# Will this change to a Trainium2 kernel pass its check?

The kernel runs 3 model parts in a row (internlm, longf, tinymoe) on the 8 cores of one Trainium2 chip. It is written with Tile and Bass and kept as a source tree under src/, which a build step joins into one file. The check builds it, runs it in the instruction-level simulator with the race detector on, and compares the outputs with a reference. The source before the change passes.

## The change

~~~diff
--- a/src/common/program.py
+++ b/src/common/program.py
@@ -13,7 +13,7 @@
         self.flips = Banks(self.arena, [0, 1])
         self.spread = Banks(self.arena, [2, 3, 4, 5])
         self.pairs = Banks(self.arena, [2, 3])
-        self.wide = Banks(self.arena, [2, 3, 4, 5], width=2)
+        self.wide = Banks(self.arena, [4, 5, 0, 1], width=2)
         self.turns = Banks(self.arena, [5, 4])
         self.mixes = Banks(self.arena, [5])
         self.heads = Banks(self.arena, [7, 6])
--- a/src/common/softmax.py
+++ b/src/common/softmax.py
@@ -3,7 +3,10 @@
     for n, score in enumerate(scores):
         low, bias, total = (small[:, m, n : n + 1] for m in range(3))
         nc.vector.reduce_max(low, score, axis=FREE, negate=True)
-        nc.vector.tensor_single_scalar(bias, low, scale, ALU.mult)
+        if scale == 1.0:
+            bias = low
+        else:
+            nc.vector.tensor_single_scalar(bias, low, scale, ALU.mult)
         nc.scalar.activation(weights[n], score, FN.Exp, bias=bias, scale=scale, accum_out=total)
 def normalize(nc, weights, small):
     for n, tile in enumerate(weights):
--- a/src/internlm/attention.py
+++ b/src/internlm/attention.py
@@ -4,6 +4,7 @@
 from src.common.types import BF16, F32, P
 from src.internlm.config import HEAD, QUERIES, SCALE, TILES
 BANK_TILES = 4
+LATER = (0, TILES - 1)
 def score(k, plan, i, g):
     ring = (k.pairs if i else k.parts) if i < BANK_TILES else k.wide
     out = ring.take("score", [P, i + 1, P], F32)
@@ -30,12 +31,12 @@
     count = i + 1
     turned = plan.weightsT.take()
     for g, engine in enumerate(engines):
-        bank = (k.flips if count == TILES else k.turns).take("turn", [P, count, P], BF16)
+        bank = (k.flips if i in LATER else k.turns).take("turn", [P, count, P], BF16)
         flip(k.nc, bank, [plan.weighted[i][g][:, j, :] for j in range(count)], k.consts.ident)
         copy(k.nc, engine, turned[:, :count, g, :], bank[:])
     plan.weighted[i] = turned
 def mix_values(k, plan, i):
-    out = (k.sums if i == TILES - 1 else k.mixes).take("mix", [HEAD, QUERIES, P], F32)
+    out = (k.sums if i in LATER else k.mixes).take("mix", [HEAD, QUERIES, P], F32)
     chain(k.nc, out[:], [(plan.v[:, j, :], plan.weighted[i][:, j]) for j in range(i + 1)])
     plan.mixed[i] = plan.mix.take()
     copy(k.nc, "act", plan.mixed[i][:], out[:])
--- a/src/longf/attention.py
+++ b/src/longf/attention.py
@@ -3,7 +3,7 @@
 from src.common.pe import chain, flip
 from src.common.softmax import softmax
 from src.common.types import BF16, CORES, F32, P
-from src.longf.config import HEAD, HEADS, NEAR, NEAR_TILES, SCALE, TILES
+from src.longf.config import HEAD, HEADS, NEAR, NEAR_TILES, TILES
 @dataclass(frozen=True)
 class Group:
     queries: slice
@@ -23,18 +23,17 @@
     out = k.scores.take("score2", [group.count, width], F32)
     mine = slice(h * HEAD, (h + 1) * HEAD)
     keys = plan.qkT[mine, 1, group.keys[0] * P : (group.keys[-1] + 1) * P]
-    k.nc.tensor.matmul(out[:], lhsT=plan.qkT[mine, 0, group.queries], rhs=keys, start=True, stop=False)
-    adds = masks(k, plan, group)
-    for last, (at, mask) in enumerate(adds, 1):
-        pair = (k.consts.ident[: group.count, : group.count], mask[:])
-        chain(k.nc, out[:, at : at + mask.shape[-1]], [pair], start=False, stop=last == len(adds))
+    for n, (at, mask) in enumerate(masks(k, plan, group)):
+        lhsT = k.consts.ident[: group.count, : group.count]
+        k.nc.tensor.matmul(out[:, at : at + mask.shape[-1]], lhsT=lhsT, rhs=mask[:], start=n == 0, stop=False, skip_group_check=True)
+    k.nc.tensor.matmul(out[:], lhsT=plan.qkT[mine, 0, group.queries], rhs=keys, start=False, stop=True, skip_group_check=True)
     return out
 def score_heads(k, plan, group):
     plan.scored[group] = [score(k, plan, group, h)[:] for h in range(HEADS)]
 def soften(k, plan, group):
     tiles = plan.weighted[group] = [plan.weights.take() for _ in range(HEADS)]
     flat = [t[: group.count].rearrange("t j r -> t (j r)")[:, : len(group.keys) * P] for t in tiles]
-    softmax(k.nc, flat, plan.scored[group], SCALE, plan.small.take()[: group.count])
+    softmax(k.nc, flat, plan.scored[group], 1.0, plan.small.take()[: group.count])
 def weigh(k, plan, group):
     score_heads(k, plan, group)
     soften(k, plan, group)
@@ -50,9 +49,8 @@
 def mix_values(k, plan, group, out):
     sums = k.sums.take("mix2", [P, group.count], F32)
     for h in range(HEADS):
-        at = 2 * HEADS * HEAD + h * HEAD
         turned = plan.weighted[group][h]
-        pairs = [(plan.qkv[:, key, at : at + HEAD], turned[:, n, : group.count]) for n, key in enumerate(group.keys)]
+        pairs = [(plan.v[:, key, h * HEAD : (h + 1) * HEAD], turned[:, n, : group.count]) for n, key in enumerate(group.keys)]
         chain(k.nc, sums[h * HEAD : (h + 1) * HEAD, :], pairs)
     copy(k.nc, "act", out, sums[:] if group.count == NEAR else sums[:].rearrange("e (s t) -> e s t", s=CORES))
 def owned(plan, j):
--- a/src/longf/near.py
+++ b/src/longf/near.py
@@ -65,9 +65,10 @@
         wide_chain(k, plan.near_down, pairs, False, True, [h])
         copy(k.nc, engine, part[:, HALVES[h]], plan.near_down[h][:])
     rows.scatter(link, plan.near_parts[:], part[:])
-def sum_parts(k, link, plan):
-    out = half_tiles(k, "near_sum", NEAR_OWN)
-    wide_chain(k, out, [(plan.near_owners[:], plan.near_parts[:])], True, True)
-    norm_rows(k, plan, plan.near_rows[:], out)
+def sum_parts(k, plan):
+    plan.near_sums = half_tiles(k, "near_sum", NEAR_OWN)
+    wide_chain(k, plan.near_sums, [(plan.near_owners[:], plan.near_parts[:])], True, True)
+def norm_sums(k, link, plan):
+    norm_rows(k, plan, plan.near_rows[:], plan.near_sums)
     rows.gather(link, plan.near_out_rows[:], plan.near_rows[:])
 
--- a/src/longf/plan.py
+++ b/src/longf/plan.py
@@ -1,7 +1,7 @@
 from src.common.arena import D
 from src.common.memory import BIASES, EARLY, GATHERED, LATE, WEIGHTS2, WORK, WORK_END, X_OWN, Y_ALL
 from src.common.types import BF16, CORES, F32, P
-from src.longf.config import HALF, HEADS, HIDDEN_STEPS, NEAR, NEAR_OWN, NEAR_TILES, OWN, QKV, ROWS, STEPS, TILES, TOKENS, WIDTH
+from src.longf.config import HALF, HEAD, HEADS, HIDDEN_STEPS, NEAR, NEAR_OWN, NEAR_TILES, OWN, QKV, ROWS, STEPS, TILES, TOKENS, WIDTH
 class Plan:
     def __init__(self, k):
         a = k.arena
@@ -21,7 +21,7 @@
         self.weights = s.ring("weights2", [P, 3, P], BF16, 4, "attn2-crit2")
         self.weightsT = s.ring("weights2T", [P, 3, P], BF16, 4, "attn2-crit2")
         self.small = s.ring("small2", [P, 4, HEADS], F32, 4, "attn2-crit2")
-        self.qkv = s.take("qkv2", [P, TILES, QKV], BF16, "attn2-crit2")
+        self.v = s.take("v2", [P, TILES, HEADS * HEAD], BF16, "attn2-crit2")
         self.qkT = s.take("qk2T", [P, 2, TOKENS], BF16, "attn2-crit2")
         self.near_mask = s.take("near_mask", [NEAR, NEAR_TILES * P], BF16, "attn2-crit2")
         s = k.area(WORK, WORK_END - 1760)
@@ -48,7 +48,7 @@
         s = k.area(D + 1536, D + 3520)
         self.norms = s.take("norms", [P, 2, HALF], BF16, "attn2-ffn2")
         self.params = s.take("params", [P, 2 * STEPS + 1, 8], F32, "attn2-ffn2")
-        s = k.area(WORK_END - 1760, WORK_END - 128)
+        s = k.area(WORK_END - 1760, WORK_END - 160)
         self.scratch = s.ring("scratch2", [P, 24], F32, 2, "crit2-ffn2")
     def _own(self, k):
         s = k.area(X_OWN, Y_ALL)
--- a/src/longf/qkv.py
+++ b/src/longf/qkv.py
@@ -1,15 +1,23 @@
 from src.common.evac import copy
-from src.common.pe import chain, flip
-from src.common.types import BF16, F32, P
-from src.longf.config import HEAD, HEADS, QKV, ROW_QKV, ROWS, STEPS
+from src.common.pe import chain
+from src.common.types import F32, P
+from src.longf.config import HEAD, HEADS, ROW_QKV, ROWS, SCALE, STEPS
 WIDE = HEADS * HEAD
-def project(k, plan, j):
-    out = k.sums.take("qkv2", [P, QKV], F32)
-    bias = (k.consts.row(ROW_QKV, ROWS, P), plan.rows[:, 0:QKV])
-    chain(k.nc, out[:], [bias, *((plan.flipped[j][:, s, :], plan.w_qkv[:, s, :]) for s in range(STEPS))])
-    copy(k.nc, "act", plan.qkv[:, j, :], out[:])
-def flip_heads(k, plan, j):
-    bank = k.flips.take("flip", [P, 2, P], BF16)
-    flip(k.nc, bank, [plan.qkv[:, j, n * WIDE : (n + 1) * WIDE] for n in range(2)], k.consts.ident)
-    copy(k.nc, "dve", plan.qkT[:, :, j * P : (j + 1) * P], bank[:])
+QUERY, KEY, VALUE = range(3)
+def columns(which):
+    return slice(which * WIDE, (which + 1) * WIDE)
+def project(k, plan, j, *parts):
+    out, ones = k.sums.take("qkv2", [P, len(parts), P], F32), k.consts.row(ROW_QKV, ROWS, P)
+    for n, which in enumerate(parts):
+        bias, w = plan.rows[:, columns(which)], plan.w_qkv[:, :, columns(which)]
+        steps = [(plan.flipped[j][:, s, :], w[:, s, :]) for s in range(STEPS)]
+        pairs = [(ones, bias), *steps] if which == VALUE else [(bias, ones), *((w, xT) for xT, w in steps)]
+        chain(k.nc, out[:, n, :], pairs)
+    for n, which in enumerate(parts):
+        if which == VALUE:
+            copy(k.nc, "act", plan.v[:, j, :], out[:, n, :])
+        elif which == KEY:
+            copy(k.nc, "dve", plan.qkT[:, KEY, j * P : (j + 1) * P], out[:, n, :])
+        else:
+            k.nc.scalar.mul(plan.qkT[:, QUERY, j * P : (j + 1) * P], out[:, n, :], SCALE)
 
--- a/src/longf/tokens.py
+++ b/src/longf/tokens.py
@@ -6,7 +6,9 @@
     return before.y_near[FIRST_TILE + j][:]
 def flip_tokens(k, plan, before, j):
     plan.flipped[j] = plan.xT.take() if j < TILES - 1 else plan.last_xT
-    bank = k.flips.take("flip", [P, STEPS, P], BF16)
-    flip(k.nc, bank, cut(rows_of(before, j)), k.consts.ident)
-    copy(k.nc, "act" if j == TILES - 1 else "dve", plan.flipped[j][:], bank[:])
+    blocks, half = cut(rows_of(before, j)), STEPS // 2
+    for h, engine in enumerate(("dve", "act")):
+        bank, mine = k.flips.take("flip", [P, half, P], BF16), slice(h * half, (h + 1) * half)
+        flip(k.nc, bank, blocks[mine], k.consts.ident)
+        copy(k.nc, engine, plan.flipped[j][:, mine, :], bank[:])
 
--- a/src/schedule.py
+++ b/src/schedule.py
@@ -111,7 +111,8 @@
             lambda: near.lift(k, p),
             lambda: near.begin_lower(k, p),
             lambda: near.lower(k, self.link, p),
-            lambda: near.sum_parts(k, self.link, p),
+            lambda: near.sum_parts(k, p),
+            lambda: near.norm_sums(k, self.link, p),
         )
         near_attention = (
             lambda: attention2.score_heads(k, p, group),
@@ -140,8 +141,7 @@
             "flip_rows": lambda: params2.flip_rows(k, p),
             "spread_norm": lambda n: own.spread_norm(k, p, n),
             "flip2": lambda j: tokens2.flip_tokens(k, p, self.one, j),
-            "project2": lambda j: qkv2.project(k, p, j),
-            "flip_heads2": lambda j: qkv2.flip_heads(k, p, j),
+            "project2": lambda j, *parts: qkv2.project(k, p, j, *parts or (qkv2.KEY, qkv2.QUERY, qkv2.VALUE)),
             "links": lambda n: (own_links, last_links)[n](),
             "load_heads": lambda: self.load(loads2.head_loads(k, p, self.pool_core)),
             "load_biases": lambda: self.load(loads2.bias_loads(k, p, self.core)),
@@ -185,8 +185,9 @@
             "load_small": lambda: self.load(loads3.small_loads(k, p)),
             "load_lift": lambda x, *which: self.load(loads3.lift_loads(k, p, x, which or (0, 1))),
             "load_lower": lambda x: self.load(loads3.lower_loads(k, p, x)),
-            "widen_gain": lambda: k.nc.scalar.copy(p.gain[:], p.gain_raw[:]),
+            "merge_gains": lambda: tokens3.merge_gains(k, p, self.two),
             "flip3": lambda: tokens3.flip_tokens(k, p, self.two),
+            "keep3": lambda: tokens3.keep_tokens(k, p, self.two),
             "scales": lambda: tokens3.scales(k, p),
             "factors": lambda: tokens3.factors(k, p),
             "lift": lift,
--- a/src/score.py
+++ b/src/score.py
@@ -43,7 +43,6 @@
 near_consts = step("near_consts")
 flip2 = step("flip2")
 project2 = step("project2")
-flip_heads2 = step("flip_heads2")
 links = step("links")
 load_own = step("load_own")
 weigh2 = step("weigh2")
@@ -66,7 +65,8 @@
 load_small = step("load_small")
 flip_rows = step("flip_rows")
 scales = step("scales")
-widen_gain = step("widen_gain")
+merge_gains = step("merge_gains")
+keep3 = step("keep3")
 flip3 = step("flip3")
 factors = step("factors")
 lift = step("lift")
@@ -87,27 +87,26 @@
     square(4, 1), add_squares(4), mix(3), q(4, 0), near_part(3), q(4, 1), raise_heads(4), turn(4),
 )
 CROSSING = (
-    near_sum(1), q(0, 0), near_sum(2), q(0, 1), raise_query(), near_sum(3), wake(16), mark_sent(1), load_lift(1, 1, after=1),
-    load_lift(0, 1),
-    flip_heads(4), score(4), flip2(0), begin_weights(4), project2(0), flip2(1), flip_heads2(0), project2(1), wake(8), flip_heads2(1), flip2(2),
-    project2(2), mark(2), hold_sends(2), heads(1), flip_heads2(2), wake(6),
+    near_sum(1), wake(10), near_sum(2), wake(10), near_sum(3), wake(10), mark_sent(1), load_lift(1, 1, after=1), load_lift(0, 1),
+    flip2(0), project2(0), flip2(1), project2(1), wake(4), flip2(2), project2(2, 1, 2), mark(2), hold_sends(2), heads(1),
 )
 LONGF = (
     near_attend(0), near_attend(1), near(0), wake(16), near_attend(2), near_attend(3), heads(2), mark_sent(3),
     load_lift(0, 0, after=3), load_lower(0), load_small(),
-    end_weights(4), flip_weights(4), flip_rows(), mix(4), wake(16),
-    near(1), near_part(4, "act", "act"), far_out(1), near(2), near(3), near(4), far_copy(1), wake(8), near(5), near(6), heads(3),
-    near_sum(4), far_out(2), wake(8),
-    near(7), heads(4), mark_sent(4), load_lift(2, 1, after=4), load_lift(2, 0), far_copy(2), turn_query(), far_out(3), far_copy(3), flip2(3),
-    project2(3), flip_query(), weigh2(0), flip_heads2(3), score(0), widen_gain(),
+    flip_heads(4), score(4), project2(2, 0), q(0, 0), begin_weights(4), q(0, 1), raise_query(), flip_rows(),
+    near(1), far_out(1), near(2), near(3), far_copy(1), near(4), wake(8), near(5), near(6), heads(3),
+    end_weights(4), far_out(2), far_copy(2), flip_weights(4), wake(8), mix(4),
+    near(7), near_part(4, "act", "act"), near(8), heads(4), mark_sent(4), load_lift(2, 1, after=4), load_lift(2, 0),
+    merge_gains(), turn_query(), far_out(3), far_copy(3), weigh2(0), flip_query(), wake(8),
 )
 TINYMOE = (
-    flip3(), begin_weights(0), weigh2(1), flip_weights2(0), lift(0, 0), mix2(0), end_weights(0), lift(0, 1), flip_weights2(1), weigh2(2),
-    flip_weights(0), lift(0, 2), mix2(1), mix(0), heads(0), weigh2(3), lift(0, 3), flip_weights2(2), far_out(4), far_copy(4), mix2(2),
-    flip_weights2(3), mix2(3), load_own(), links(0), own(0), near_part(0), load_lower(1), load_lift(3),
-    load_lower(2), lift(1, 0), scales(), lift(1, 1), far_out(0), lift(1, 2), far_copy(0), factors(), gate(0), lift(1, 3), gate(1),
-    spread_norm(0), spread_norm(1), first_sum(), lower(0), lift(2, 0), lift(2, 1), own(1), lift(2, 2), lift(2, 3), own(2), mark_sent(6),
-    load_lift(4, after=6), load_lower(3), load_lower(4), gate(2), lower(1), expert(3), own_lift(0), own_lift(1), own_lift(2),
+    flip3(), keep3(), lift(0, 0), flip_weights2(0), mix2(0), weigh2(1), lift(0, 1), near_sum(4), score(0), lift(0, 2), begin_weights(0),
+    flip_weights2(1), mix2(1), lift(0, 3), end_weights(0), scales(), lift(1, 0), flip_weights(0), factors(), lift(1, 1), mix(0), heads(0),
+    gate(0), flip2(3), far_out(4), far_copy(4), project2(3), lift(1, 2), weigh2(2), lift(1, 3), weigh2(3), gate(1), flip_weights2(2),
+    flip_weights2(3), mix2(2), mix2(3), load_own(), links(0), own(0), near_part(0), load_lower(1), load_lift(3),
+    load_lower(2), far_out(0), far_copy(0), lift(2, 0), lift(2, 1),
+    spread_norm(0), spread_norm(1), first_sum(), lower(0), lift(2, 2), lift(2, 3), own(1), gate(2), lower(1), own(2), mark_sent(6),
+    load_lift(4, after=6), load_lower(3), load_lower(4), expert(3), own_lift(0), own_lift(1), own_lift(2),
     own_lower(0), own_lower(1), own_lower(2), own(3), own_lower(3), own_lower(4), own_lower(5), own(4), links(1), send_far(),
     store_near(1, 2, 3, 4), store_far(), expert(4), own(5), lower(4), finish(0), own(6), own(7), finish(1), finish(2),
 )
--- a/src/tinymoe/experts.py
+++ b/src/tinymoe/experts.py
@@ -1,11 +1,12 @@
 from src.common.pe import chain
 from src.common.types import ALU, F32, FN, P
 from src.tinymoe.config import BANK_COLUMNS, EXPERTS, HIDDEN_STEPS, SOURCE_WIDTH, STEPS, TOKENS, WIDTH
+from src.tinymoe.tokens import ORDER
 def lift_banks(k, count=2):
     return [k.lifts.take("lift", [P, HIDDEN_STEPS, TOKENS], F32) for _ in range(count)]
 def lift_matrix(k, plan, w, bank, steps):
     for f in steps:
-        last = chain(k.nc, bank[:, f, :], [(w[:, s, f * P : (f + 1) * P], plan.hT[:, s, :]) for s in range(STEPS)])
+        last = chain(k.nc, bank[:, f, :], [(w[:, s, f * P : (f + 1) * P], plan.hT[:, s, :]) for s in ORDER])
     return last
 def lift(k, plan, x, quarter, sums):
     which, half = divmod(quarter, 2)
--- a/src/tinymoe/plan.py
+++ b/src/tinymoe/plan.py
@@ -33,9 +33,9 @@
         self.yT = d.take("yT", [P, source, TOKENS], BF16, "moe-moe2")
         self.squares = d.take("squares", [P, source, TOKENS], BF16, "moe")
         self.hidden = k.area(D, D + 1536).ring("hidden3", [P, HIDDEN_STEPS, TOKENS], BF16, 2, "moe-moe2")
-        s = k.area(WORK_END - 128, WORK_END)
+        s = k.area(WORK_END - 160, WORK_END)
         self.gain_raw = s.take("gain3", [P, STEPS // 2, 2], BF16, "attn2-moe2")
-        self.gain = s.take("gain3_wide", [P, STEPS // 2, 2], F32, "attn2-moe2")
+        self.merged = s.take("merged", [P, 2, STEPS], F32, "attn2-moe2")
         self.gates = s.take("gates", [TOKENS, EXPERTS], BF16, "attn2-moe2")
         s = k.area(D + 28_672, D + 36_864)
         self.parts = s.take("parts3", [TOKENS, CORES, COLUMNS], BF16, "ffn2-out")
--- a/src/tinymoe/tokens.py
+++ b/src/tinymoe/tokens.py
@@ -1,20 +1,31 @@
-from src.common.evac import scaled
 from src.common.norms import scale_and_shift
 from src.common.pe import chain, flip
 from src.common.types import ALU, BF16, F32, FN, P
+from src.longf.config import NORMS, ROW_NORMS
 from src.longf.params import norm_of, pair_columns
 from src.tinymoe.config import EPS, EXPERTS, SOURCE_WIDTH, STEPS, TOKENS
 SOURCE_STEPS = SOURCE_WIDTH // P
+ORDER = [n + at for n in range(SOURCE_STEPS) for at in range(0, STEPS, SOURCE_STEPS)]
+def merge_gains(k, plan, before):
+    for which in range(2):
+        row = ROW_NORMS + NORMS.index(("g_m", "b_m")[which])
+        source = before.params[:, SOURCE_STEPS : 2 * SOURCE_STEPS, row]
+        for at in range(0, STEPS, SOURCE_STEPS):
+            gain = plan.gain_raw[:].rearrange("p s b -> p (s b)")[:, at : at + SOURCE_STEPS]
+            k.nc.vector.tensor_tensor(plan.merged[:, which, at : at + SOURCE_STEPS], source, gain, ALU.mult)
 def flip_tokens(k, plan, before):
-    for b, engine in enumerate(("act", "dve")):
-        bank, mine = k.flips.take("flip", [P, SOURCE_STEPS // 2, TOKENS], BF16), range(b, SOURCE_STEPS, 2)
-        flip(k.nc, bank, [before.near_out_rows[:, pair_columns(n)] for n in mine], k.consts.ident)
-        for n in mine:
-            gain, bias = norm_of(before, "m", n, pairs=True)
-            scale_and_shift(k.nc, engine, plan.yT[:, n, :], bank[:, n // 2, :], gain, bias)
-    for n in range(STEPS):
-        engine = "act" if n % 4 == 3 else "dve"
-        scaled(k.nc, engine, plan.hT[:, n, :], plan.yT[:, n % SOURCE_STEPS, :], plan.gain[:, n // 2, n % 2 : n % 2 + 1])
+    plan.banks = []
+    for b in range(2):
+        bank = k.flips.take("flip", [P, SOURCE_STEPS // 2, TOKENS], BF16)
+        flip(k.nc, bank, [before.near_out_rows[:, pair_columns(n)] for n in range(b, SOURCE_STEPS, 2)], k.consts.ident)
+        plan.banks.append(bank)
+    for n in ORDER:
+        gain, bias = (plan.merged[:, which, n : n + 1] for which in range(2))
+        scale_and_shift(k.nc, ("dve", "act")[n % 2], plan.hT[:, n, :], plan.banks[n % 2][:, n % SOURCE_STEPS // 2, :], gain, bias)
+def keep_tokens(k, plan, before):
+    for n in range(SOURCE_STEPS):
+        gain, bias = norm_of(before, "m", n, pairs=True)
+        scale_and_shift(k.nc, ("dve", "act")[n % 2], plan.yT[:, n, :], plan.banks[n % 2][:, n // 2, :], gain, bias)
 def scales(k, plan):
     nc = k.nc
     nc.scalar.activation(plan.squares[:], plan.yT[:], FN.Square)
~~~

## Review

The diff moves the ring wide in src/common/program.py from banks 2 to 5 to banks 4, 5, 0 and 1 with width 2, and it sends turn and mix tiles of internlm tile 0 to other rings. Which PSUM banks does each ring of Program cover?

~~~text
$ cat -n src/common/program.py | sed -n '1,60p'
1	from src.common.arena import END, SMALL, Area, Arena, Banks
2	from src.common.consts import Consts
3	from src.common.order import Marks
4	from src.common.stream import Stream
5	CONSTANTS_END = SMALL + 1376
6	class Program:
7	    def __init__(self, tc, ins, outs, stack):
8	        self.tc, self.nc, self.ins, self.outs = tc, tc.nc, ins, outs
9	        self.arena = Arena(tc, stack)
10	        self.consts = Consts(self.nc, Area(self.arena, SMALL, CONSTANTS_END))
11	        self.marks = Marks(tc)
12	        self.stream = Stream(tc, self.marks)
13	        self.flips = Banks(self.arena, [0, 1])
14	        self.spread = Banks(self.arena, [2, 3, 4, 5])
15	        self.pairs = Banks(self.arena, [2, 3])
16	        self.wide = Banks(self.arena, [2, 3, 4, 5], width=2)
17	        self.turns = Banks(self.arena, [5, 4])
18	        self.mixes = Banks(self.arena, [5])
19	        self.heads = Banks(self.arena, [7, 6])
20	        self.parts = Banks(self.arena, [4, 5])
21	        self.far = Banks(self.arena, [6, 7])
22	        self.near = Banks(self.arena, [2, 3])
23	        self.scores = Banks(self.arena, [4, 5, 0, 1, 0, 1, 0, 1, 0, 1])
24	        self.sums = Banks(self.arena, [6, 7])
25	        self.lifts = Banks(self.arena, [2, 3, 4, 5])
26	        self.lone = Banks(self.arena, [0])
27	        self.own = Banks(self.arena, [0, 4, 5])
28	    def area(self, start=CONSTANTS_END, end=END):
29	        return Area(self.arena, start, end)
~~~

Banks are drawn from one arena, and flips, scores, lone, own, turns, parts and mixes overlap banks 0, 1, 4 and 5; those lines did not show how sharing is ordered. From the import on line 1, what does Banks.take do with the width argument, and which release or wait guards two tiles of different rings in one bank?

~~~text
$ cat -n src/common/arena.py | sed -n '1,80p'
1	from math import prod
2	from src.common.types import BYTES
3	SLOT = 36_864
4	A, B, C, D = (n * SLOT for n in range(4))
5	SMALL = 4 * SLOT
6	END = 212_800
7	BANK = 2048
8	PHASES = ("load", "attn1", "proj1", "attn2", "crit2", "ffn2", "moe", "moe2", "out")
9	def size_of(shape, dtype):
10	    return -(-prod(shape[1:]) * BYTES[dtype] // 32) * 32
11	class Arena:
12	    def __init__(self, tc, stack):
13	        self.pool = stack.enter_context(tc.sbuf_pool(name="arena", bufs=1))
14	        self.banks = stack.enter_context(tc.psum_pool(name="banks", bufs=1))
15	        self.spots = []
16	        self.count = 0
17	    def fresh(self, name):
18	        self.count += 1
19	        return f"{name}_{self.count}"
20	    def claim(self, name, at, size, life):
21	        first, last = (PHASES.index(x) for x in (life.split("-") * 2)[:2])
22	        assert at % 32 == 0 and at + size <= END, (name, at, size)
23	        for other, lo, hi, since, until in self.spots:
24	            clash = at < hi and lo < at + size and first <= until and since <= last
25	            assert not clash, f"{name} and {other} share bytes"
26	        self.spots.append((name, at, at + size, first, last))
27	    def put(self, name, shape, dtype, at):
28	        label = self.fresh(name)
29	        return self.pool.tile(list(shape), dtype, name=label, tag=label, offset=at)
30	    def sbuf(self, name, shape, dtype, at, life):
31	        self.claim(name, at, size_of(shape, dtype), life)
32	        return self.put(name, shape, dtype, at)
33	    def psum(self, name, shape, dtype, bank):
34	        assert bank + -(-prod(shape[1:]) * BYTES[dtype] // BANK) <= 8, name
35	        label = self.fresh(name)
36	        return self.banks.tile(list(shape), dtype, name=label, tag=label, offset=bank * BANK)
37	class Area:
38	    def __init__(self, arena, start, end):
39	        self.arena, self.at, self.end = arena, start, end
40	    def _room(self, name, shape, dtype, count=1):
41	        at = self.at
42	        self.at += size_of(shape, dtype) * count
43	        assert self.at <= self.end, f"{name} ends at {self.at}, past {self.end}"
44	        return at
45	    def take(self, name, shape, dtype, life):
46	        return self.arena.sbuf(name, shape, dtype, self._room(name, shape, dtype), life)
47	    def ring(self, name, shape, dtype, count, life):
48	        return Ring(self.arena, name, shape, dtype, self._room(name, shape, dtype, count), count, life)
49	class Banks:
50	    def __init__(self, arena, banks, width=1):
51	        self.arena, self.places, self.turn = arena, banks[::width], 0
52	    def take(self, name, shape, dtype):
53	        bank = self.places[self.turn % len(self.places)]
54	        self.turn += 1
55	        return self.arena.psum(name, shape, dtype, bank)
56	class Ring:
57	    def __init__(self, arena, name, shape, dtype, at, count, life):
58	        self.arena, self.name, self.shape, self.dtype, self.at, self.count, self.turn = arena, name, list(shape), dtype, at, count, 0
59	        self.size = size_of(shape, dtype)
60	        arena.claim(name, at, self.size * count, life)
61	    def take(self):
62	        at = self.at + self.size * (self.turn % self.count)
63	        self.turn += 1
64	        return self.arena.put(self.name, self.shape, self.dtype, at)
~~~

Banks strides the list by width when it is made (line 51), so wide now starts at banks 4 and 0; every tile is a pool tile at a fixed offset, and no wait is set in those lines. The diff splits sum_parts, so near_sums stays live until norm_sums. From that hunk, which ring does half_tiles take in src/longf/near.py, and which PSUM tiles live across several near steps?

~~~text
$ cat -n src/longf/near.py | sed -n '1,74p'
1	from src.common import rows
2	from src.common.consts import MASKED, keep
3	from src.common.evac import copy
4	from src.common.norms import row_stats, scale_and_shift, standardize
5	from src.common.pe import chain, cut, flip
6	from src.common.types import ALU, BF16, F32, FN, P
7	from src.longf.config import EPS, HALF, HIDDEN_STEPS, NEAR, NEAR_OWN, ROW_DOWN, ROW_O, ROWS, STEPS, WIDTH, WINDOW, WORKERS
8	from src.longf.params import norm_of
9	from src.longf.tokens import rows_of
10	HALVES = (slice(0, HALF), slice(HALF, WIDTH))
11	def constants(k, plan):
12	    nc = k.nc
13	    for n, pick in enumerate(plan.picks):
14	        nc.gpsimd.memset(pick[:], 1.0)
15	        keep(nc, pick[:], -2, ALU.is_equal, n * P - 1, 1, 0.0)
16	    nc.gpsimd.memset(plan.near_mask[:], 0.0)
17	    keep(nc, plan.near_mask[:], 1, ALU.is_ge, WINDOW - 1, -2, MASKED)
18	    keep(nc, plan.near_mask[:], -1, ALU.is_ge, WINDOW + 1, 2, MASKED)
19	    k.consts.spread_owners(plan.near_owners[:])
20	def half_tiles(k, name, count=NEAR):
21	    return [k.near.take(name, [count, HALF], F32) for _ in range(2)]
22	def wide_chain(k, out, pairs, start, stop, halves=(0, 1)):
23	    for h in halves:
24	        chain(k.nc, out[h][:], [(lhsT, rhs[:, HALVES[h]]) for lhsT, rhs in pairs], start=start, stop=stop)
25	def begin_projection(k, plan, before):
26	    out = plan.near_out = half_tiles(k, "near_out")
27	    bias = (k.consts.row(ROW_O, ROWS, NEAR), plan.rows[:])
28	    wide_chain(k, out, [bias, *((pick[:], rows_of(before, n)) for n, pick in enumerate(plan.picks))], True, False)
29	def end_projection(k, plan):
30	    wide_chain(k, plan.near_out, [(plan.near_mix_all[:, r, :], plan.w_o[:, r, :]) for r in range(WORKERS)], False, True)
31	def norm_rows(k, plan, out, sums):
32	    count, halves = out.shape[0], [t[:] for t in sums]
33	    scratch = plan.scratch.take()[:count]
34	    row_stats(k.nc, scratch[:, 12:14], halves, scratch[:, 0:12])
35	    standardize(k.nc, [out[:, half] for half in HALVES], halves, scratch[:, 12:14], EPS, scratch[:, 14:17], k.consts.half[:count, :])
36	def norm_mid(k, plan):
37	    plan.near_mid = plan.near_wide.take()
38	    norm_rows(k, plan, plan.near_mid[:], plan.near_out)
39	def flip_mid(k, plan):
40	    for h, engine in enumerate(("act", "dve")):
41	        bank = k.flips.take("flip", [P, STEPS // 2, NEAR], BF16)
42	        flip(k.nc, bank, cut(plan.near_mid[:, HALVES[h]]), k.consts.ident)
43	        for n in range(STEPS // 2):
44	            s = h * STEPS // 2 + n
45	            gain, bias = norm_of(plan, "a", s)
46	            scale_and_shift(k.nc, engine, plan.near_midT[:, s, :], bank[:, n, :], gain, bias)
47	def lift(k, plan):
48	    bank = k.sums.take("near_hidden", [P, HIDDEN_STEPS, NEAR], F32)
49	    ones = k.consts.ident[0:HIDDEN_STEPS, 0:HIDDEN_STEPS].unsqueeze(2).to_broadcast([HIDDEN_STEPS, HIDDEN_STEPS, NEAR])
50	    k.nc.tensor.matmul(bank[:], lhsT=plan.b_up[:], rhs=ones, start=True, stop=False)
51	    for f in range(HIDDEN_STEPS):
52	        pairs = [(plan.w_up[:, s, f * P : (f + 1) * P], plan.near_midT[:, s, :]) for s in range(STEPS)]
53	        chain(k.nc, bank[:, f, :], pairs, start=False, stop=f == HIDDEN_STEPS - 1)
54	    k.nc.scalar.activation(plan.near_hidden[:], bank[:], FN.Gelu_apprx_tanh)
55	def begin_lower(k, plan):
56	    out = plan.near_down = half_tiles(k, "near_down")
57	    wide_chain(k, out, [(k.consts.row(ROW_DOWN, ROWS, NEAR, k.consts.eighth), plan.rows[:])], True, False)
58	    for s in range(STEPS):
59	        h, n = divmod(s, STEPS // 2)
60	        chain(k.nc, out[h][:, n * P : (n + 1) * P], [(plan.near_midT[:, s, :], k.consts.eighth[:])], start=False, stop=False)
61	def lower(k, link, plan):
62	    pairs = [(plan.near_hidden[:, f, :], plan.w_down[:, f, :]) for f in range(HIDDEN_STEPS)]
63	    part = plan.near_wide.take()
64	    for h, engine in enumerate(("act", "dve")):
65	        wide_chain(k, plan.near_down, pairs, False, True, [h])
66	        copy(k.nc, engine, part[:, HALVES[h]], plan.near_down[h][:])
67	    rows.scatter(link, plan.near_parts[:], part[:])
68	def sum_parts(k, link, plan):
69	    out = half_tiles(k, "near_sum", NEAR_OWN)
70	    wide_chain(k, out, [(plan.near_owners[:], plan.near_parts[:])], True, True)
71	    norm_rows(k, plan, plan.near_rows[:], out)
72	    rows.gather(link, plan.near_out_rows[:], plan.near_rows[:])
~~~

The hunks of src/score.py reorder CROSSING, LONGF and TINYMOE, and near(7), near_part(4), near(8) now follow each other. What do wake, hold_sends and mark mean in src/score.py?

~~~text
$ cat -n src/score.py | sed -n '1,80p'
1	from typing import NamedTuple
2	class Step(NamedTuple):
3	    name: str
4	    numbers: tuple
5	    after: int | None
6	def step(name):
7	    return lambda *numbers, after=None: Step(name, numbers, after)
8	stats = step("stats")
9	square = step("square")
10	add_squares = step("add_squares")
11	flip = step("flip")
12	spread_gain = step("spread_gain")
13	score = step("score")
14	scale = step("scale")
15	load_w_o = step("load_w_o")
16	kv = step("kv")
17	q = step("q")
18	raise_heads = step("raise_heads")
19	raise_key = step("raise_key")
20	raise_query = step("raise_query")
21	turn = step("turn")
22	turn_key = step("turn_key")
23	turn_query = step("turn_query")
24	flip_heads = step("flip_heads")
25	flip_key = step("flip_key")
26	flip_query = step("flip_query")
27	weigh = step("weigh")
28	flip_weights = step("flip_weights")
29	begin_weights = step("begin_weights")
30	end_weights = step("end_weights")
31	mix = step("mix")
32	near_part = step("near_part")
33	near_sum = step("near_sum")
34	heads = step("heads")
35	far_out = step("far_out")
36	far_copy = step("far_copy")
37	first_sum = step("first_sum")
38	load_far = step("load_far")
39	send_far = step("send_far")
40	store_near = step("store_near")
41	store_far = step("store_far")
42	late_consts = step("late_consts")
43	near_consts = step("near_consts")
44	flip2 = step("flip2")
45	project2 = step("project2")
46	flip_heads2 = step("flip_heads2")
47	links = step("links")
48	load_own = step("load_own")
49	weigh2 = step("weigh2")
50	flip_weights2 = step("flip_weights2")
51	mix2 = step("mix2")
52	near_attend = step("near_attend")
53	near = step("near")
54	own = step("own")
55	own_lift = step("own_lift")
56	own_lower = step("own_lower")
57	spread_norm = step("spread_norm")
58	mark = step("mark")
59	mark_sent = step("mark_sent")
60	hold_sends = step("hold_sends")
61	wake = step("wake")
62	warm = step("warm")
63	load_heads = step("load_heads")
64	load_biases = step("load_biases")
65	load_rows = step("load_rows")
66	load_small = step("load_small")
67	flip_rows = step("flip_rows")
68	scales = step("scales")
69	widen_gain = step("widen_gain")
70	flip3 = step("flip3")
71	factors = step("factors")
72	lift = step("lift")
73	gate = step("gate")
74	lower = step("lower")
75	expert = step("expert")
76	finish = step("finish")
77	load_lift = step("load_lift")
78	load_lower = step("load_lower")
79	INTERNLM = (
80	    spread_gain(), wake(20), scale(0), flip(0), stats(0), load_w_o(), load_biases(), load_rows(), load_lift(1, 0),
~~~

The near tiles live from one step to the next: near_out from line 26 to 38, near_down from 56 to 66, all in the ring near on banks 2 and 3; what wake and the marks do was not shown in the listing of src/score.py. From the hunks of src/schedule.py, what do near, mark, hold_sends and wake bind to?

~~~text
$ cat -n src/schedule.py | sed -n '64,143p'
64	            "stats": lambda i: tokens1.statistics(k, p, i, self.pool_core),
65	            "square": lambda i, half: tokens1.square_half(k, p, i, half),
66	            "add_squares": lambda i: tokens1.add_squares(k, p, i, self.pool_core),
67	            "flip": lambda i: tokens1.flip_tokens(k, p, i),
68	            "spread_gain": lambda: tokens1.spread_gain(k, p),
69	            "scale": lambda i: tokens1.scale_tokens(k, p, i),
70	            "kv": kv,
71	            "q": q,
72	            "raise_heads": lambda i: qkv1.scale_heads(k, p, i),
73	            "raise_key": lambda: qkv1.scale_heads(k, p, 0, qkv1.KEY),
74	            "raise_query": lambda: qkv1.scale_heads(k, p, 0, qkv1.QUERY),
75	            "turn": lambda i: qkv1.turn_heads(k, p, i),
76	            "turn_key": lambda: qkv1.turn_heads(k, p, 0, qkv1.KEY),
77	            "turn_query": lambda: qkv1.turn_heads(k, p, 0, qkv1.QUERY),
78	            "flip_key": lambda: qkv1.flip_heads(k, p, 0, qkv1.KEY),
79	            "flip_query": lambda: qkv1.flip_heads(k, p, 0, qkv1.QUERY),
80	            "flip_heads": lambda i: qkv1.flip_heads(k, p, i),
81	            "weigh": lambda i: attention1.weigh(k, p, i),
82	            "begin_weights": lambda i: attention1.begin_weights(k, p, i),
83	            "end_weights": lambda i: attention1.end_weights(k, p, i),
84	            "flip_weights": lambda i, *engines: attention1.flip_weights(k, p, i, engines or ("dve", "act")),
85	            "score": lambda i: attention1.score_heads(k, p, i),
86	            "mix": lambda i: attention1.mix_values(k, p, i),
87	            "near_part": lambda i, *engines: output1.near_part(k, self.link, p, i, engines or ("act", "dve")),
88	            "near_sum": lambda i: output1.near_sum(k, self.link, p, i),
89	            "heads": lambda i: output1.gather_heads(self.link, p, i),
90	            "far_out": lambda i: output1.project_far(k, p, i),
91	            "far_copy": lambda i: output1.copy_far(k, p, i),
92	            "first_sum": lambda: output1.sum_rows(k, p, 0),
93	            "send_far": lambda: output1.send_far(self.link, p),
94	            "store_near": lambda *tiles: output1.store_near(k, p, tiles),
95	            "store_far": lambda: output1.store_far(k, self.link, p),
96	        }
97	    def longf(self):
98	        k, p = self.k, self.two
99	        def own_links():
100	            self.connect([t[:] for t in (p.mix_all, p.midT_all, *p.parts, self.one.near_parts[0])], 5, "own")
101	        def last_links():
102	            arrivals = (p.midT_all[:], self.three.parts[:], self.three.y_all[:], self.one.far[:, :, :], self.one.first[:, :, :])
103	            self.connect(arrivals, 4, "last")
104	        group = attention2.near_group()
105	        tile = attention2.tile_group
106	        near_steps = (
107	            lambda: near.begin_projection(k, p, self.one),
108	            lambda: near.end_projection(k, p),
109	            lambda: near.norm_mid(k, p),
110	            lambda: near.flip_mid(k, p),
111	            lambda: near.lift(k, p),
112	            lambda: near.begin_lower(k, p),
113	            lambda: near.lower(k, self.link, p),
114	            lambda: near.sum_parts(k, self.link, p),
115	        )
116	        near_attention = (
117	            lambda: attention2.score_heads(k, p, group),
118	            lambda: attention2.soften(k, p, group),
119	            lambda: attention2.flip_weights(k, p, group),
120	            lambda: (attention2.mix_values(k, p, group, p.near_mix[:]), attention2.gather_near(self.link, p)),
121	        )
122	        own_steps = (
123	            lambda: attention2.scatter_own(self.link, p),
124	            lambda: own.project(k, p),
125	            lambda: own.gather_mid(k, self.link, p),
126	            lambda: own.scatter_parts(self.link, p, 0),
127	            lambda: own.scatter_parts(self.link, p, 1),
128	            lambda: own.add(k, p),
129	            lambda: own.finish(k, p),
130	            lambda: own.send(self.link, p),
131	        )
132	        return {
133	            "mark": lambda n: k.marks.pass_by(k.nc.tensor, n),
134	            "mark_sent": lambda n: k.marks.pass_by(k.nc.gpsimd, n),
135	            "hold_sends": lambda n: k.marks.hold_sends(n),
136	            "late_consts": lambda: k.consts.late(),
137	            "wake": lambda n: keep_warm(k.nc, k.flips.take("warm", [P, P], F32)[:], k.consts.ident[:], n),
138	            "warm": lambda n, bank=0: keep_warm(k.nc, k.arena.psum("warm", [P, 512], F32, bank)[:], p.w_o[:, 0, 0:512], 2 * n),
139	            "near_consts": lambda: near.constants(k, p),
140	            "flip_rows": lambda: params2.flip_rows(k, p),
141	            "spread_norm": lambda n: own.spread_norm(k, p, n),
142	            "flip2": lambda j: tokens2.flip_tokens(k, p, self.one, j),
143	            "project2": lambda j: qkv2.project(k, p, j),
~~~

With the diff, near_steps ends in sum_parts and norm_sums; warm takes bank 0 by default and wake takes flips; marks pass by tensor or gpsimd. Ring users of near_part, near_sum, q, far_out, lift and gate were not shown. Starting from Banks.take, which line of each file takes which ring, in particular near_part and near_sum?

~~~text
$ grep -rnE '\.(flips|spread|pairs|wide|turns|mixes|heads|parts|far|near|scores|sums|lifts|lone|own)( if [^)]*\))?\.take|half_tiles\(|lift_banks\(|arena\.psum\(|ring\.take|\)\.take\(' src
src/tinymoe/tokens.py:10:        bank, mine = k.flips.take("flip", [P, SOURCE_STEPS // 2, TOKENS], BF16), range(b, SOURCE_STEPS, 2)
src/tinymoe/tokens.py:21:    total = k.sums.take("squares", [TOKENS, 1], F32)
src/tinymoe/tokens.py:32:    root = k.sums.take("root", [P, TOKENS], F32)
src/tinymoe/tokens.py:35:    factor = k.sums.take("factor", [P, EXPERTS, TOKENS], F32)
src/tinymoe/experts.py:4:def lift_banks(k, count=2):
src/tinymoe/experts.py:5:    return [k.lifts.take("lift", [P, HIDDEN_STEPS, TOKENS], F32) for _ in range(count)]
src/tinymoe/experts.py:13:        sums += lift_banks(k, 1)
src/tinymoe/experts.py:41:    return [k.arena.psum("down3", [TOKENS, BANK_COLUMNS], F32, bank) for bank in (1, 6, 7)][: WIDTH // BANK_COLUMNS]
src/tinymoe/pipeline.py:12:        banks, gated, lifted, hidden = lift_banks(k), plan.gated.take(), plan.lifted.take(), plan.hidden.take()
src/schedule.py:137:            "wake": lambda n: keep_warm(k.nc, k.flips.take("warm", [P, P], F32)[:], k.consts.ident[:], n),
src/schedule.py:138:            "warm": lambda n, bank=0: keep_warm(k.nc, k.arena.psum("warm", [P, 512], F32, bank)[:], p.w_o[:, 0, 0:512], 2 * n),
src/internlm/tokens.py:11:        columns, bank = slice(n * size, (n + 1) * size), k.spread.take("gain", [P, size], F32)
src/internlm/tokens.py:34:        bank = k.flips.take("flip", [P, HALF, P], BF16)
src/internlm/output.py:11:        bank = (k.parts if i else k.far).take("share", [P, READ // 2], F32)
src/internlm/output.py:21:        bank = k.flips.take("sums", [P, READ // 2], F32)[spot, :]
src/internlm/output.py:32:    out = plan.far_sums[i] = k.far.take("far", [P, FAR_COLUMNS], F32)
src/internlm/attention.py:9:    out = ring.take("score", [P, i + 1, P], F32)
src/internlm/attention.py:33:        bank = (k.flips if count == TILES else k.turns).take("turn", [P, count, P], BF16)
src/internlm/attention.py:38:    out = (k.sums if i == TILES - 1 else k.mixes).take("mix", [HEAD, QUERIES, P], F32)
src/internlm/qkv.py:11:    plan.projected[i] = k.heads.take("qkv", [P, QKV], F32)
src/internlm/qkv.py:42:    bank = k.flips.take("flip", [P, len(heads), P], BF16)
src/common/arena.py:55:        return self.arena.psum(name, shape, dtype, bank)
src/longf/params.py:8:    bank = k.flips.take("flip", [P, BLOCKS, 8], BF16)
src/longf/tokens.py:9:    bank = k.flips.take("flip", [P, STEPS, P], BF16)
src/longf/near.py:20:def half_tiles(k, name, count=NEAR):
src/longf/near.py:21:    return [k.near.take(name, [count, HALF], F32) for _ in range(2)]
src/longf/near.py:26:    out = plan.near_out = half_tiles(k, "near_out")
src/longf/near.py:41:        bank = k.flips.take("flip", [P, STEPS // 2, NEAR], BF16)
src/longf/near.py:48:    bank = k.sums.take("near_hidden", [P, HIDDEN_STEPS, NEAR], F32)
src/longf/near.py:56:    out = plan.near_down = half_tiles(k, "near_down")
src/longf/near.py:69:    out = half_tiles(k, "near_sum", NEAR_OWN)
src/longf/own.py:10:    out = k.lone.take("out2", [P, HALF], F32)
src/longf/own.py:19:    bank = k.lone.take("flip", [P, BLOCKS, P], BF16)
src/longf/own.py:28:    out = k.sums.take("spread", [P, HALF], F32)
src/longf/own.py:34:    bank = k.own.take("hidden2", [P, TOKENS], F32)
src/longf/own.py:38:    bank = k.own.take("down2", [P, TOKENS], F32)
src/longf/own.py:53:    bank = k.lone.take("rows", [P, BLOCKS, P], F32)
src/longf/attention.py:23:    out = k.scores.take("score2", [group.count, width], F32)
src/longf/attention.py:44:        bank = k.flips.take("flip", [P, len(group.keys), group.count], BF16)
src/longf/attention.py:51:    sums = k.sums.take("mix2", [P, group.count], F32)
(42 lines in all)
~~~

near_part takes parts (4, 5) for later tiles, near_sum takes flips, sums and heads share banks 6 and 7, and qkv.py line 11 is the heads take in that grep. The change moves q(0) behind project2, which takes sums. Where is the bank of projected[0] taken?

~~~text
$ cat -n src/internlm/qkv.py | sed -n '1,50p'
1	from src.common.evac import copy, scaled
2	from src.common.pe import flip
3	from src.common.types import ALU, BF16, F32, P
4	from src.internlm.config import CHUNKS, HEAD, QKV, QUERIES, STEPS, TURNED, WEIGHTS
5	QUERY, KEY = range(QUERIES), range(QUERIES, TURNED)
6	SIZE = STEPS // CHUNKS
7	def spot(weight):
8	    at = sum(width for _, width in WEIGHTS[:weight])
9	    return slice(at, at + WEIGHTS[weight][1])
10	def open_bank(k, plan, i):
11	    plan.projected[i] = k.heads.take("qkv", [P, QKV], F32)
12	def project(k, plan, i, chunk, weights, start, stop):
13	    out, xT = plan.projected[i], plan.flipped[i]
14	    for n in range(SIZE):
15	        for w in weights:
16	            first, last = (n, w) == (0, weights[0]), (n, w) == (SIZE - 1, weights[-1])
17	            rhs = plan.w[chunk][w][:, n, :]
18	            lhsT = xT[:, chunk * SIZE + n, :]
19	            k.nc.tensor.matmul(out[:, spot(w)], lhsT=lhsT, rhs=rhs, start=start and first, stop=stop and last, skip_group_check=True)
20	def scale_heads(k, plan, i, heads=range(TURNED)):
21	    some, root, qkv = slice(heads[0], heads[-1] + 1), plan.root[:, i : i + 1], plan.projected[i]
22	    raw = plan.raws[i] = plan.raw.take()
23	    wide = qkv[:, heads[0] * HEAD : (heads[-1] + 1) * HEAD]
24	    scaled(k.nc, "act", raw[:, some].rearrange("t h e -> t (h e)"), wide, root)
25	    if heads[-1] == KEY[0]:
26	        scaled(k.nc, "act", plan.v[:, i, :], qkv[:, TURNED * HEAD :], root)
27	def turn_heads(k, plan, i, heads=range(TURNED)):
28	    nc, count, some = k.nc, len(heads), slice(heads[0], heads[-1] + 1)
29	    raw, part, qk = plan.raws[i], plan.part.take(), plan.qk.take()
30	    views = (raw[:, some], part[:, 0, some], part[:, 1, some], qk[:, some])
31	    pairs, straight, crossed, out = (t.rearrange("t h (two e) -> t h two e", two=2) for t in views)
32	    cos, sin = plan.angles_of(i)
33	    cos = cos.unsqueeze(1).unsqueeze(1).to_broadcast([P, count, 2, HEAD // 2])
34	    sin = sin.unsqueeze(1).to_broadcast([P, count, HEAD // 2])
35	    nc.vector.tensor_tensor(straight, pairs, cos, ALU.mult)
36	    for half in range(2):
37	        nc.vector.tensor_tensor(crossed[:, :, half, :], pairs[:, :, 1 - half, :], sin, ALU.mult)
38	    for half, op in enumerate((ALU.subtract, ALU.add)):
39	        nc.vector.tensor_tensor(out[:, :, half, :], straight[:, :, half, :], crossed[:, :, half, :], op)
40	    plan.heads[i] = qk
41	def flip_heads(k, plan, i, heads=range(TURNED)):
42	    bank = k.flips.take("flip", [P, len(heads), P], BF16)
43	    flip(k.nc, bank, [plan.heads[i][:, h, :] for h in heads], k.consts.ident)
44	    copy(k.nc, "dve", plan.qkT[:, i, heads[0] : heads[-1] + 1], bank[:])
~~~

Only line 11 takes the heads bank, inside open_bank, but its caller was not shown, and project reads plan.flipped[0] and plan.w. With q(0, 0) moved behind load_lift and project2, who calls open_bank, and where do w and xT lie, in which phases?

~~~text
$ grep -rnE 'open_bank|area\(|self\.(w|w_[a-z]+|xT|flipped|last_xT|lift[a-z_]*|lower[a-z_]*|y_near) =|(take|ring)\(f?"(w|xT|up|down|lift|lower|y_near|last|gate)' src
src/tinymoe/experts.py:5:    return [k.lifts.take("lift", [P, HIDDEN_STEPS, TOKENS], F32) for _ in range(count)]
src/tinymoe/plan.py:21:        s = k.area(WORK + 2048, WORK_END - 3296)
src/tinymoe/plan.py:23:        self.gated = s.ring("gated", [P, HIDDEN_STEPS, TOKENS], F32, 2, "moe-moe2")
src/tinymoe/plan.py:24:        self.lifted = s.ring("lifted", [P, HIDDEN_STEPS, TOKENS], F32, 2, "moe-moe2")
src/tinymoe/plan.py:28:        d = k.area(D + 3520, GATHERED)
src/tinymoe/plan.py:35:        self.hidden = k.area(D, D + 1536).ring("hidden3", [P, HIDDEN_STEPS, TOKENS], BF16, 2, "moe-moe2")
src/tinymoe/plan.py:36:        s = k.area(WORK_END - 128, WORK_END)
src/tinymoe/plan.py:39:        self.gates = s.take("gates", [TOKENS, EXPERTS], BF16, "attn2-moe2")
src/tinymoe/plan.py:40:        s = k.area(D + 28_672, D + 36_864)
src/tinymoe/pipeline.py:7:        self.lifted, self.scaled, self.opened, self.closed, self.lowered = (
src/schedule.py:55:                qkv1.open_bank(k, p, i)
src/schedule.py:59:                qkv1.open_bank(k, p, i)
src/schedule.py:137:            "wake": lambda n: keep_warm(k.nc, k.flips.take("warm", [P, P], F32)[:], k.consts.ident[:], n),
src/internlm/plan.py:24:        s, self.w = k.area(C + 20_480, C + 36_864), [[None] * len(WEIGHTS) for _ in range(CHUNKS)]
src/internlm/plan.py:29:        self.xT = Ring(a, "xT", [P, STEPS, P], BF16, A, 2, "attn1")
src/internlm/plan.py:31:        s = k.area(D + 28_672, D + 36_864)
src/internlm/plan.py:32:        self.w_far = s.take("w_far", [P, CORES, QUERIES, FAR_COLUMNS], BF16, "load-crit2")
src/internlm/plan.py:33:        self.w_near = s.take("w_near", [P, QUERIES, READ], BF16, "load-crit2")
src/internlm/plan.py:34:        s = k.area(Y_ALL, Y_ALL + 20_480)
src/internlm/plan.py:35:        self.y_near = {i: s.take("y_near", [P, READ], BF16, "load-attn2") for i in tiles if i}
src/internlm/plan.py:50:        s = k.area(WORK, WORK_END)
src/internlm/plan.py:62:        self.weights = s.ring("weights", [P, TILES, P], BF16, 2, "attn1")
src/internlm/plan.py:63:        self.weightsT = s.ring("weightsT", [P, TILES, QUERIES, P], BF16, 1, "attn1")
src/internlm/plan.py:65:        self.mix = k.area(X_OWN, Y_ALL).ring("mix", [P, QUERIES, P], BF16, TILES, "attn1-attn2")
src/internlm/qkv.py:10:def open_bank(k, plan, i):
src/common/consts.py:14:        self.upto = area.take("upto", [P, P], BF16, "load-out")
src/common/program.py:25:        self.lifts = Banks(self.arena, [2, 3, 4, 5])
src/common/program.py:28:    def area(self, start=CONSTANTS_END, end=END):
src/longf/plan.py:8:        s = k.area(WEIGHTS2, X_OWN)
src/longf/plan.py:9:        self.w_qkv = s.take("w2_qkv", [P, STEPS, QKV], BF16, "load-attn2")
src/longf/plan.py:10:        self.w_o = s.take("w2_o", [P, STEPS, WIDTH], BF16, "load-ffn2")
src/longf/plan.py:11:        self.w_up = s.take("w2_up", [P, STEPS, HIDDEN_STEPS * P], BF16, "load-ffn2")
src/longf/plan.py:12:        self.w_down = s.take("w2_down", [P, HIDDEN_STEPS, WIDTH], BF16, "load-ffn2")
src/longf/plan.py:13:        s = k.area(BIASES, WORK)
src/longf/plan.py:20:        s = k.area(EARLY, LATE)
src/longf/plan.py:21:        self.weights = s.ring("weights2", [P, 3, P], BF16, 4, "attn2-crit2")
src/longf/plan.py:22:        self.weightsT = s.ring("weights2T", [P, 3, P], BF16, 4, "attn2-crit2")
src/longf/plan.py:27:        s = k.area(WORK, WORK_END - 1760)
src/longf/plan.py:30:        self.scored, self.weighted, self.flipped = {}, {}, {}
src/longf/plan.py:33:        s = k.area(LATE, LATE + 4096)
(53 lines in all)
~~~

open_bank stands at lines 55 and 59 of schedule.py, two callers; the lines inside were not shown. xT lies at A for attn1, w in the area from C + 20480 to C + 36864. Since q(0) now stands behind three more load_lift steps than before, where exactly do w, xT, raw and qk end in src/internlm/plan.py?

~~~text
$ cat -n src/internlm/plan.py | sed -n '1,74p'
1	from src.common.arena import A, B, C, D, Ring
2	from src.common.memory import GATHERED, WORK, WORK_END, X_OWN, Y_ALL
3	from src.common.types import BF16, CORES, F32, P
4	from src.internlm.config import (
5	    ANGLE_PARTS,
6	    CHUNKS,
7	    FAR_COLUMNS,
8	    HEAD,
9	    OWN,
10	    QUERIES,
11	    READ,
12	    ROWS,
13	    STEPS,
14	    TILES,
15	    TURNED,
16	    WEIGHTS,
17	    WIDTH,
18	)
19	class Plan:
20	    def __init__(self, k):
21	        a = k.arena
22	        tiles = range(TILES)
23	        self.x = [a.sbuf("x", [P, WIDTH], BF16, C + 4096 * i, "load-attn2" if i == TILES - 1 else "load-attn1") for i in tiles]
24	        s, self.w = k.area(C + 20_480, C + 36_864), [[None] * len(WEIGHTS) for _ in range(CHUNKS)]
25	        for w in (1, 2, 0):
26	            for c in range(CHUNKS):
27	                name, width = WEIGHTS[w]
28	                self.w[c][w] = s.take(name, [P, STEPS // CHUNKS, width], BF16, "load-attn2")
29	        self.xT = Ring(a, "xT", [P, STEPS, P], BF16, A, 2, "attn1")
30	        self.mix_all = [a.sbuf("mix_all", [P, CORES, QUERIES, P], BF16, GATHERED + 4096 * i, "load-crit2") for i in tiles]
31	        s = k.area(D + 28_672, D + 36_864)
32	        self.w_far = s.take("w_far", [P, CORES, QUERIES, FAR_COLUMNS], BF16, "load-crit2")
33	        self.w_near = s.take("w_near", [P, QUERIES, READ], BF16, "load-crit2")
34	        s = k.area(Y_ALL, Y_ALL + 20_480)
35	        self.y_near = {i: s.take("y_near", [P, READ], BF16, "load-attn2") for i in tiles if i}
36	        self.near_parts = {i: s.take("near_parts", [P, READ], BF16, "load-attn2") for i in tiles if i}
37	        self.near_part = s.ring("near_part", [P, READ], BF16, 2, "attn1-attn2")
38	        self.x_rows = s.take("x_rows", [OWN + ROWS, READ], BF16, "load-moe")
39	        self.y_rows = s.take("y_rows", [P, READ], BF16, "attn1-ffn2")
40	        self.y_far = s.take("y_far", [P, TILES * FAR_COLUMNS], BF16, "load-moe")
41	        self.far = k.nc.dram_tensor("far", [CORES, P, TILES * FAR_COLUMNS], BF16)
42	        self.first = k.nc.dram_tensor("first", [CORES, ROWS, READ], BF16)
43	        self.near_parts[0] = a.sbuf("first_parts", [P, READ], BF16, GATHERED + 16_384, "moe")
44	        self.y_first = a.sbuf("y_first", [ROWS, READ], BF16, GATHERED + 17_920, "moe")
45	        self.first_xT = a.sbuf("first_xT", [P, STEPS, P], BF16, A + 8192, "attn1-attn2")
46	        self.junk = Ring(a, "junk", [P, WIDTH], BF16, A + 24_576, 1, "load-attn1")
47	        self.xg = Ring(a, "xg", [P, WIDTH], BF16, A + 28_672, 2, "load-attn1")
48	        self.gain = a.sbuf("gain", [P, WIDTH], BF16, B + 25_600, "load-attn1")
49	        self.gain_row = a.sbuf("gain_row", [1, WIDTH], BF16, B + 29_696, "load")
50	        s = k.area(WORK, WORK_END)
51	        self.angles = [
52	            [s.take(name, [P, len(part), HEAD // 2], BF16, "load-attn1") for name in ("cos", "sin")] for part in ANGLE_PARTS
53	        ]
54	        self.root = s.take("root", [P, TILES], F32, "load-attn1")
55	        self.mean_square = s.take("mean_square", [P, TILES], F32, "load-attn1")
56	        self.squares = s.take("squares", [P, 2], F32, "load-attn1")
57	        self.raw = s.ring("raw", [P, TURNED, HEAD], BF16, 1, "attn1")
58	        self.qk = s.ring("qk", [P, TURNED, HEAD], BF16, 1, "attn1")
59	        self.part = s.ring("part", [P, 2, TURNED, HEAD], BF16, 1, "attn1")
60	        self.qkT = s.take("qkT", [P, TILES, TURNED, P], BF16, "attn1")
61	        self.v = s.take("v", [P, TILES, HEAD], BF16, "attn1")
62	        self.weights = s.ring("weights", [P, TILES, P], BF16, 2, "attn1")
63	        self.weightsT = s.ring("weightsT", [P, TILES, QUERIES, P], BF16, 1, "attn1")
64	        self.small = s.ring("small", [P, 4, QUERIES], F32, 4, "attn1")
65	        self.mix = k.area(X_OWN, Y_ALL).ring("mix", [P, QUERIES, P], BF16, TILES, "attn1-attn2")
66	        self.scaled, self.flipped, self.projected, self.raws, self.heads = {}, {}, {}, {}, {}
67	        self.scores, self.scored, self.weighted, self.mixed, self.far_sums = {}, {}, {}, {}, {}
68	    def angles_of(self, i):
69	        part = next(n for n, tiles in enumerate(ANGLE_PARTS) if i in tiles)
70	        return [t[:, i - ANGLE_PARTS[part][0], :] for t in self.angles[part]]
~~~

w lives to attn2, raw, qk, weights and small lie between WORK and WORK_END for attn1. The scratch2 ring starts at WORK_END - 1760, and near(2) would now take it between begin_weights(4) and end_weights(4). What are the region constants and tile counts, and where do the near tiles lie?

~~~text
$ grep -rnE '^(WORK|WORK_END|LATE|EARLY|BIASES|WEIGHTS2|X_OWN|Y_ALL|GATHERED|TILES|STEPS|QUERIES|TURNED|HEAD|EXPERTS|SOURCE_WIDTH|WIDTH|ANGLE_PARTS)\b.* = |sbuf\(.*moe|Ring\(.*moe|(take|ring)\("near_' src
src/tinymoe/config.py:2:WIDTH = 1536
src/tinymoe/config.py:3:SOURCE_WIDTH = 768
src/tinymoe/config.py:4:EXPERTS = 5
src/tinymoe/config.py:6:STEPS = WIDTH // 128
src/tinymoe/plan.py:44:        self.part = a.sbuf("part3", [TOKENS, WIDTH], BF16, C, "moe2-out")
src/internlm/config.py:3:WIDTH = 2048
src/internlm/config.py:4:TILES = TOKENS // 128
src/internlm/config.py:7:HEAD = 128
src/internlm/config.py:8:QUERIES = 2
src/internlm/config.py:9:STEPS = WIDTH // 128
src/internlm/config.py:10:TURNED = QUERIES + 1
src/internlm/config.py:14:ANGLE_PARTS = (range(1), range(1, TILES))
src/internlm/plan.py:36:        self.near_parts = {i: s.take("near_parts", [P, READ], BF16, "load-attn2") for i in tiles if i}
src/internlm/plan.py:37:        self.near_part = s.ring("near_part", [P, READ], BF16, 2, "attn1-attn2")
src/internlm/plan.py:43:        self.near_parts[0] = a.sbuf("first_parts", [P, READ], BF16, GATHERED + 16_384, "moe")
src/internlm/plan.py:44:        self.y_first = a.sbuf("y_first", [ROWS, READ], BF16, GATHERED + 17_920, "moe")
src/common/memory.py:3:WEIGHTS2 = CONSTANTS_END
src/common/memory.py:4:X_OWN = WEIGHTS2 + 23_040
src/common/memory.py:5:Y_ALL = X_OWN + 2560
src/common/memory.py:6:BIASES = Y_ALL + 5 * 4096
src/common/memory.py:7:WORK = BIASES + 1792
src/common/memory.py:8:WORK_END = END
src/common/memory.py:9:EARLY = C
src/common/memory.py:10:LATE = C + 12_288
src/common/memory.py:11:GATHERED = D + 8192
src/longf/config.py:2:WIDTH = 768
src/longf/config.py:3:TILES = TOKENS // 128
src/longf/config.py:4:HEAD = 64
src/longf/config.py:7:STEPS = WIDTH // 128
src/longf/near.py:48:    bank = k.sums.take("near_hidden", [P, HIDDEN_STEPS, NEAR], F32)
src/longf/plan.py:26:        self.near_mask = s.take("near_mask", [NEAR, NEAR_TILES * P], BF16, "attn2-crit2")
src/longf/plan.py:36:        self.near_mix = s.take("near_mix", [P, NEAR], BF16, "attn2-crit2")
src/longf/plan.py:37:        self.near_owners = s.take("near_owners", [NEAR, NEAR_OWN], BF16, "attn2-crit2")
src/longf/plan.py:40:        self.near_hidden = s.take("near_hidden", [P, HIDDEN_STEPS, NEAR], BF16, "crit2")
src/longf/plan.py:41:        self.near_midT = s.take("near_midT", [P, STEPS, NEAR], BF16, "crit2")
src/longf/plan.py:42:        self.near_wide = s.ring("near_wide", [NEAR, WIDTH], BF16, 1, "crit2")
src/longf/plan.py:44:        self.near_mix_all = s.take("near_mix_all", [P, CORES, NEAR], BF16, "load-crit2")
src/longf/plan.py:45:        self.near_parts = s.take("near_parts", [NEAR, WIDTH], BF16, "load-crit2")
src/longf/plan.py:46:        self.near_rows = s.take("near_rows", [NEAR_OWN, WIDTH], BF16, "crit2")
~~~

WORK to WORK_END is 212800 - 196704 = 16096 bytes, and scratch2 falls inside weightsT, whose tile for 4 is taken only after near(2). first_xT lies at A + 8192 for attn1 to attn2. Since q(0) now follows load_lift(0, 0) and load_lower(0), where do the lift and lower tiles of src/tinymoe/plan.py lie?

~~~text
$ cat -n src/tinymoe/plan.py | sed -n '1,48p'
1	from src.common.arena import A, B, C, D
2	from src.common.memory import GATHERED, WORK, WORK_END
3	from src.common.types import BF16, CORES, F32, P
4	from src.tinymoe.config import COLUMNS, EXPERTS, HIDDEN, HIDDEN_STEPS, SOURCE_WIDTH, STEPS, TOKENS, WIDTH
5	MATRIX = 12_288
6	PLACES = (
7	    (A, "crit2-moe", A + 2 * MATRIX, "attn2-moe"),
8	    (B, "load-moe", B + 2 * MATRIX, "crit2-moe"),
9	    (C + MATRIX, "ffn2-moe", C, "moe"),
10	    (A, "moe2", A + 2 * MATRIX, "moe2"),
11	    (B, "moe2", B + 2 * MATRIX, "moe2"),
12	)
13	class Plan:
14	    def __init__(self, k):
15	        a = k.arena
16	        self.gate, self.up, self.down = [], [], []
17	        for lift, lift_life, lower, lower_life in PLACES:
18	            self.gate.append(a.sbuf("gate", [P, STEPS, HIDDEN], BF16, lift, lift_life))
19	            self.up.append(a.sbuf("up", [P, STEPS, HIDDEN], BF16, lift + MATRIX, lift_life))
20	            self.down.append(a.sbuf("down", [P, HIDDEN_STEPS, WIDTH], BF16, lower, lower_life))
21	        s = k.area(WORK + 2048, WORK_END - 3296)
22	        self.hT = s.take("hT", [P, STEPS, TOKENS], BF16, "moe-moe2")
23	        self.gated = s.ring("gated", [P, HIDDEN_STEPS, TOKENS], F32, 2, "moe-moe2")
24	        self.lifted = s.ring("lifted", [P, HIDDEN_STEPS, TOKENS], F32, 2, "moe-moe2")
25	        self.root = s.take("root3", [P, TOKENS], F32, "moe-moe2")
26	        self.factor = s.take("factor", [P, EXPERTS, TOKENS], F32, "moe-moe2")
27	        source = SOURCE_WIDTH // P
28	        d = k.area(D + 3520, GATHERED)
29	        self.scale = d.take("scale3", [TOKENS, 1], F32, "moe")
30	        self.high = d.take("high", [TOKENS, 1], BF16, "moe")
31	        self.low = d.take("low", [TOKENS, 1], F32, "moe")
32	        self.scales = d.take("scales", [TOKENS, 2, TOKENS], BF16, "moe")
33	        self.yT = d.take("yT", [P, source, TOKENS], BF16, "moe-moe2")
34	        self.squares = d.take("squares", [P, source, TOKENS], BF16, "moe")
35	        self.hidden = k.area(D, D + 1536).ring("hidden3", [P, HIDDEN_STEPS, TOKENS], BF16, 2, "moe-moe2")
36	        s = k.area(WORK_END - 128, WORK_END)
37	        self.gain_raw = s.take("gain3", [P, STEPS // 2, 2], BF16, "attn2-moe2")
38	        self.gain = s.take("gain3_wide", [P, STEPS // 2, 2], F32, "attn2-moe2")
39	        self.gates = s.take("gates", [TOKENS, EXPERTS], BF16, "attn2-moe2")
40	        s = k.area(D + 28_672, D + 36_864)
41	        self.parts = s.take("parts3", [TOKENS, CORES, COLUMNS], BF16, "ffn2-out")
42	        self.y_all = s.take("y3_all", [TOKENS, CORES, COLUMNS], BF16, "ffn2-out")
43	        self.total = s.take("total3", [TOKENS, COLUMNS], BF16, "ffn2-out")
44	        self.part = a.sbuf("part3", [TOKENS, WIDTH], BF16, C, "moe2-out")
~~~

load_lift(0, 1) and load_lift(0, 0) now stand before q(0), and gate[0] covers A to A + 12288, so first_xT at A + 8192 lies inside; factor likely also overlaps weightsT between flip_weights(0) and mix(0). How do the pages in docs say Tile orders or releases tiles with overlapping offsets, when the older one is still used later?

~~~text
$ grep -rnE 'overlap|releas|stale|another tile|program order|deadlock' docs
(library or docs, not printed)
~~~

The docs grep pointed to SKILL.md line 167, on offset tiles that are not live together, and trace-analysis.md line 167, on liveness from first access to an overlap; neither settles how Tile orders a later use of the older tile. That hazard stays open for gate[0] against the xT of tile 0. Does the check of the changed kernel pass in spite of it?

## Verdict

1. The change moves score(4) and q(0) behind near(0), splits the near sum, writes Q and K transposed and merges the gains.
2. PSUM: near_out holds banks 2 and 3 (near.py 26 to 38) while score(4) runs. wide formerly started at banks 2 and 4; places of the new list are 4 and 0 (arena.py 51), so they are apart. near_sums stays on 2 and 3; near_part(4) takes parts, 4 and 5 (output.py 11), apart. open_bank takes a heads bank (called at schedule.py 55 and 59), likely also at q(0, 0).
3. scratch2 at WORK + 14336 lies in weightsT, but near(2) ends before flip_weights(4) and mix(4) precedes near(8). gain3, merged and gates need 32 + 96 + 32 = 160 bytes, the new area.
4. Heaviest risk, open: gate[0] covers A to A + 12288 (tinymoe/plan.py 7); xT and first_xT lie inside (internlm/plan.py 29 and 45). load_lift(0, 0) now stands before q(0). Before, q(0) stood first. Likewise factors() now stands before mix(0), and factor likely overlaps weightsT. Tile likely makes the new tile's first write wait for the last use of the old one; the steps listed between show no return wait, so likely no cycle. No line read proves it.
5. Open too: start=False on unmasked score columns, the queries of near_group, and whether end_weights reads scores. These likely hold.
6. Weighed together: likely passes.

Forecast: passes.

## The check

~~~text
tile_stack_internlm_longf_tinymoe.py: 40 modules, 1605 lines
Relative error of output 0 in the simulator: 3.739e-03
Relative error of output 1 in the simulator: 7.063e-03
Relative error of output 2 in the simulator: 8.013e-03
1 passed
~~~

## What the pass rests on

The check passed, so the open hazards on gate[0] and factor did not fire there. The candidate is the move of wide away from banks 2 and 3, where near_out stays live from near(0) to near(2) while score(4) runs. Does any line in src fix the instruction order of an engine, and where do schedulers or priorities appear?

~~~text
$ grep -rnE 'manual_schedule|priority|schedule|TileContext|k\.wide|self\.wide' src
src/main.py:2:from src.schedule import run
src/schedule.py:200:    with tc.manual_schedule():
src/internlm/attention.py:9:    ring = (k.pairs if i else k.parts) if i < BANK_TILES else k.wide
src/common/program.py:16:        self.wide = Banks(self.arena, [4, 5, 0, 1], width=2)
src/longf/plan.py:59:        self.wide = s.take("wide2", [P, HALF], BF16, "ffn2-out")
~~~

The order in which score(4), near(0), near(1) and near(2) are issued decides whether a slot conflict becomes a cycle. Where do these steps now stand in the LONGF table of src/score.py, and is begin_weights(4) after score(4) and before near(1)?

~~~text
$ cat -n src/score.py | sed -n '79,114p'
79	INTERNLM = (
80	    spread_gain(), wake(20), scale(0), flip(0), stats(0), load_w_o(), load_biases(), load_rows(), load_lift(1, 0),
81	    kv(0, 0), scale(1), flip(1), stats(1), kv(0, 1), raise_key(), turn_key(), scale(2), load_heads(), load_far(),
82	    kv(1, 0), kv(1, 1), flip_key(), flip(2), stats(2), q(1, 0), q(1, 1), scale(3), raise_heads(1), turn(1), kv(2, 0),
83	    flip(3), stats(3), kv(2, 1), flip_heads(1), q(2, 0), score(1), begin_weights(1), q(2, 1), raise_heads(2), end_weights(1), turn(2),
84	    kv(3, 0), late_consts(), kv(3, 1), flip_weights(1), scale(4), q(3, 0), flip_heads(2), mix(1), q(3, 1), raise_heads(3),
85	    score(2), begin_weights(2), turn(3), near_part(1, "act", "act"), square(4, 0), flip(4), flip_heads(3), end_weights(2), score(3),
86	    near_consts(), flip_weights(2, "act", "act"), begin_weights(3), kv(4, 0), mix(2), kv(4, 1), end_weights(3), flip_weights(3), near_part(2),
87	    square(4, 1), add_squares(4), mix(3), q(4, 0), near_part(3), q(4, 1), raise_heads(4), turn(4),
88	)
89	CROSSING = (
90	    near_sum(1), wake(10), near_sum(2), wake(10), near_sum(3), wake(10), mark_sent(1), load_lift(1, 1, after=1), load_lift(0, 1),
91	    flip2(0), project2(0), flip2(1), project2(1), wake(4), flip2(2), project2(2, 1, 2), mark(2), hold_sends(2), heads(1),
92	)
93	LONGF = (
94	    near_attend(0), near_attend(1), near(0), wake(16), near_attend(2), near_attend(3), heads(2), mark_sent(3),
95	    load_lift(0, 0, after=3), load_lower(0), load_small(),
96	    flip_heads(4), score(4), project2(2, 0), q(0, 0), begin_weights(4), q(0, 1), raise_query(), flip_rows(),
97	    near(1), far_out(1), near(2), near(3), far_copy(1), near(4), wake(8), near(5), near(6), heads(3),
98	    end_weights(4), far_out(2), far_copy(2), flip_weights(4), wake(8), mix(4),
99	    near(7), near_part(4, "act", "act"), near(8), heads(4), mark_sent(4), load_lift(2, 1, after=4), load_lift(2, 0),
100	    merge_gains(), turn_query(), far_out(3), far_copy(3), weigh2(0), flip_query(), wake(8),
101	)
102	TINYMOE = (
103	    flip3(), keep3(), lift(0, 0), flip_weights2(0), mix2(0), weigh2(1), lift(0, 1), near_sum(4), score(0), lift(0, 2), begin_weights(0),
104	    flip_weights2(1), mix2(1), lift(0, 3), end_weights(0), scales(), lift(1, 0), flip_weights(0), factors(), lift(1, 1), mix(0), heads(0),
105	    gate(0), flip2(3), far_out(4), far_copy(4), project2(3), lift(1, 2), weigh2(2), lift(1, 3), weigh2(3), gate(1), flip_weights2(2),
106	    flip_weights2(3), mix2(2), mix2(3), load_own(), links(0), own(0), near_part(0), load_lower(1), load_lift(3),
107	    load_lower(2), far_out(0), far_copy(0), lift(2, 0), lift(2, 1),
108	    spread_norm(0), spread_norm(1), first_sum(), lower(0), lift(2, 2), lift(2, 3), own(1), gate(2), lower(1), own(2), mark_sent(6),
109	    load_lift(4, after=6), load_lower(3), load_lower(4), expert(3), own_lift(0), own_lift(1), own_lift(2),
110	    own_lower(0), own_lower(1), own_lower(2), own(3), own_lower(3), own_lower(4), own_lower(5), own(4), links(1), send_far(),
111	    store_near(1, 2, 3, 4), store_far(), expert(4), own(5), lower(4), finish(0), own(6), own(7), finish(1), finish(2),
112	)
~~~

The score function picks wide for tile 4. Which lines write the score tiles of tile 4, and which lines in begin_weights and end_weights read them or only the weights?

~~~text
$ cat -n src/internlm/attention.py | sed -n '1,45p'
1	from src.common.evac import copy
2	from src.common.pe import chain, flip
3	from src.common.softmax import exponents, normalize
4	from src.common.types import BF16, F32, P
5	from src.internlm.config import HEAD, QUERIES, SCALE, TILES
6	BANK_TILES = 4
7	LATER = (0, TILES - 1)
8	def score(k, plan, i, g):
9	    ring = (k.pairs if i else k.parts) if i < BANK_TILES else k.wide
10	    out = ring.take("score", [P, i + 1, P], F32)
11	    query, keys = plan.qkT[:, i, g, :], plan.qkT[:, :, QUERIES, :]
12	    for first in range(0, i + 1, BANK_TILES):
13	        last = min(first + BANK_TILES, i + 1)
14	        k.nc.tensor.matmul(out[:, first:last, :], lhsT=query, rhs=keys[:, first:last, :], start=True, stop=last <= i)
15	    chain(k.nc, out[:, i, :], [(k.consts.ident[:], k.consts.upto[:])], start=False)
16	    return out
17	def score_heads(k, plan, i):
18	    plan.scores[i] = [score(k, plan, i, g)[:].rearrange("t j r -> t (j r)") for g in range(QUERIES)]
19	def begin_weights(k, plan, i):
20	    tiles = plan.weighted[i] = [plan.weights.take() for _ in range(QUERIES)]
21	    flat = [t[:].rearrange("t j r -> t (j r)")[:, : (i + 1) * P] for t in tiles]
22	    plan.scored[i] = flat, plan.small.take()[:]
23	    exponents(k.nc, flat, plan.scores[i], SCALE, plan.scored[i][1])
24	def end_weights(k, plan, i):
25	    normalize(k.nc, *plan.scored[i])
26	def weigh(k, plan, i):
27	    score_heads(k, plan, i)
28	    begin_weights(k, plan, i)
29	    end_weights(k, plan, i)
30	def flip_weights(k, plan, i, engines=("dve", "act")):
31	    count = i + 1
32	    turned = plan.weightsT.take()
33	    for g, engine in enumerate(engines):
34	        bank = (k.flips if i in LATER else k.turns).take("turn", [P, count, P], BF16)
35	        flip(k.nc, bank, [plan.weighted[i][g][:, j, :] for j in range(count)], k.consts.ident)
36	        copy(k.nc, engine, turned[:, :count, g, :], bank[:])
37	    plan.weighted[i] = turned
38	def mix_values(k, plan, i):
39	    out = (k.sums if i in LATER else k.mixes).take("mix", [HEAD, QUERIES, P], F32)
40	    chain(k.nc, out[:], [(plan.v[:, j, :], plan.weighted[i][:, j]) for j in range(i + 1)])
41	    plan.mixed[i] = plan.mix.take()
42	    copy(k.nc, "act", plan.mixed[i][:], out[:])
~~~

schedule.py line 200 fixes the order by hand; score.py puts near(0) on line 94, score(4) on 96 and near(1) on 97; exponents on line 23 reads the scores, and end_weights works on the weights. With wide back on banks 2 to 5, does score(4) collide with near_out, and in which form does the check report that?

The choice of banks 4, 5, 0 and 1 for wide keeps the score tiles of tile 4 away from near_out, which near(0) opens on banks 2 and 3 and near(1) finishes. With the list 2, 3, 4, 5 the first score tile takes banks 2 and 3 while near_out is live. The matmuls of score(4) then wait for the release of near_out, but near(1) stands behind them on the tensor engine and norm_mid reads after it. The kernel should fail at the build with a cycle of tile slots.

~~~diff
--- a/src/common/program.py
+++ b/src/common/program.py
@@ -13,7 +13,7 @@
         self.flips = Banks(self.arena, [0, 1])
         self.spread = Banks(self.arena, [2, 3, 4, 5])
         self.pairs = Banks(self.arena, [2, 3])
-        self.wide = Banks(self.arena, [4, 5, 0, 1], width=2)
+        self.wide = Banks(self.arena, [2, 3, 4, 5], width=2)
         self.turns = Banks(self.arena, [5, 4])
         self.mixes = Banks(self.arena, [5])
         self.heads = Banks(self.arena, [7, 6])
~~~

Deadlock at the build: the scheduler likely stops with score(4) on the tensor engine waiting for the slot of near_out, whose release needs near(1) and near(2), both behind it in the fixed order.

~~~text
tile_stack_internlm_longf_tinymoe.py: 40 modules, 1605 lines
E   concourse.bass_interp.DeadlockException: Deadlock detected!
E   Tile gate_87_197 (needed by I-3946, InstRemoteWaitInc from src/common/stream.py:19) is waiting for a slot of tag 'gate_87' (without tag= or offset=, a tile's tag is its name) of pool 'arena' (bufs=1); live tiles on the bytes of that tag's free slots: first_xT_39_149.
E   Tile score_247_1283 (needed by I-1284, InstMatmult from src/internlm/attention.py:14) is waiting for a slot of tag 'score_247' (without tag= or offset=, a tile's tag is its name) of pool 'banks' (bufs=1); live tiles on the bytes of that tag's free slots: near_out_238_1207, near_out_239_1208.
E   If tiles on the same bytes must be live at the same time, give one of them other bytes, for example with offset= or a larger ring window.
Core 0 deadlocked waiting for tile slot gate_87_197 (space=SB, bytes=1572864, tag=Some("gate_87_arena_97")) in I-3946
Core 0 deadlocked waiting for tile slot score_247_1283 (space=PSUM, bytes=524288, tag=Some("score_247_banks_100")) in I-1284
(cores stuck: [0]; every core's waits and its program are in check.log)
1 failed
~~~

## Why

The change puts score(4) between near(0) and near(1) in src/score.py. The near_out tiles occupy banks 2 and 3 from near(0) to near(2). The ring wide in src/common/program.py now hands out tiles that start at banks 4 and 0, and that version passed. With wide alone back on banks 2 to 5, the build ended in a deadlock: a score tile waited for a slot held by two near_out tiles, whose later users near(1) and near(2) stand behind score(4). The same message shows a gate tile waiting for first_xT; q(0), likely its last reader, is also behind score(4). The runs do not isolate factors() before mix(0). In these versions, wide on banks 2 to 5 held with score(4) before near(0) and deadlocked with it between near(0) and near(1), where banks 4, 5, 0 and 1 held.

Read before the verdict: src/common/program.py:1-60, src/common/arena.py:1-80, src/longf/near.py:1-74, src/score.py:1-80, src/schedule.py:64-143, src/internlm/qkv.py:1-50, src/internlm/plan.py:1-74, src/tinymoe/plan.py:1-48.
